# Will this change to a Trainium2 kernel pass its check?

The kernel runs 4 model parts in a row (falcon, t5enc, olmo, t5dec) on the 8 cores of one Trainium2 chip. It is written with Tile and Bass and kept as a source tree under src/, which a build step joins into one file. The check builds it, runs it in the instruction-level simulator with the race detector on, and compares the outputs with a reference. The source before the change passes.

## The change

~~~diff
--- a/src/common/constants.py
+++ b/src/common/constants.py
@@ -13,7 +13,7 @@
         self.nc, self.arena, self.at = nc, arena, TOP
         self.ident = self._tile("ident", [P, P], BF)
         self.identf = self._tile("identf", [P, P], F32)
-        self.minus_half = self._tile("minus_half", [P, 2], F32)
+        self.minus_half = self._tile("minus_half", [P, 8], F32)
         self.masks = self._tile("masks", [P, 4 * P], BF)
         self.zeros = self.masks[:, 0:P]
         self.causal = self.masks[:, 3 * P : 4 * P]
--- a/src/common/handover.py
+++ b/src/common/handover.py
@@ -3,8 +3,9 @@
 from src.common.hw import CW
 from src.common.routes import share
 class Handed:
-    def __init__(self, tiles, own=None, arrival=None):
+    def __init__(self, tiles, own=None, arrival=None, sums=(), landings=()):
         self.tiles, self.own, self.arrival = [flat(t) for t in tiles], own, arrival
+        self.sums, self.landings = sums, landings
 def columns_to_all(ex, name, dst, src, settle=None):
     ex.gather(name, dst, src, settle=settle, **COLUMNS)
 def rows_to_all(ex, name, dst, src):
--- a/src/common/norms.py
+++ b/src/common/norms.py
@@ -18,8 +18,8 @@
     layer.nc.scalar.activation(out, sums, ACTF.Ln, scale=scale, bias=eps)
     layer.nc.scalar.activation(out, out, ACTF.Exp, scale=-0.5)
 def split_in_two(engine, out, x):
-    engine.tensor_copy(out[:, 0:1], x)
-    engine.tensor_tensor(out[:, 1:2], x, out[:, 0:1], ALU.subtract)
+    engine.tensor_copy(out[:, :, 0], x)
+    engine.tensor_tensor(out[:, :, 1], x, out[:, :, 0], ALU.subtract)
 def column_to_rows(layer, bank, summands, identity, out):
     for n, column in enumerate(summands):
         lhsT, last = column.broadcast_to([column.shape[0], P]), n == len(summands) - 1
--- a/src/falcon/layer.py
+++ b/src/falcon/layer.py
@@ -6,7 +6,7 @@
 from src.falcon.attention import plan_attention, plan_exchange_mix
 from src.falcon.config import DC, NB, NS
 from src.falcon.constants import plan_constants, plan_zero_scores
-from src.falcon.mlp import plan_down, plan_load_w_down, plan_load_w_up, plan_up
+from src.falcon.mlp import plan_base, plan_down, plan_load_w_down, plan_load_w_up, plan_up
 from src.falcon.oproj import plan_ln2, plan_loads_o, plan_o_proj
 from src.falcon.output import handed, make_output_tiles, plan_output
 from src.falcon.plan import PLAN, SLOTS_DOWN, SLOTS_UP
@@ -52,17 +52,19 @@
         plan_load_w_down(self, 2, mixed, 1.8)
         plan_load_w_down(self, 3, self.up_read[3][0:1], 1.9)
         plan_load_w_down(self, 0, self.up_read[3][1:2], 2.0)
+        self.base = [plan_base(self, s, mixed) for s in range(NS)]
         self.plan.run()
     def exchange_down(self):
         recv = (self.at("recv", [P, 3, DC], BF, f"recv{s}", plus=s * 3 * KB) for s in range(NS))
         self.recv = self.lands(*recv)
         make_output_tiles(self)
         return self.block(SLOTS_DOWN)
-    def down(self):
-        self.down_steps = Steps(self.tc, "down", SUMMED)
+    def down(self, beside):
+        self.down_steps, self.summed = Steps(self.tc, "down", SUMMED), {}
         for s in range(NS):
             for lo, width, ready in plan_down(self, s):
                 plan_output(self, s, lo, width, ready)
+        beside(self)
         self.plan.run()
         return handed(self)
 
--- a/src/falcon/mlp.py
+++ b/src/falcon/mlp.py
@@ -56,6 +56,7 @@
         )
     deps = [*k.hid_ready[s], *k.ready_down[i]]
     summed = k.op(f"{tag}.{i}.{lo}", {"pe": (mm_us(width, KF), section)}, deps, 50 + s, tag, opens=tag_of)
+    k.summed.setdefault((s, i), summed)
     a = k.op(f"{tag}.{i}.{lo}.copy", {"act": (act_us(width), lambda: None)}, [summed], 9, closes=[summed])
     landed = k.recv[s][:, i - 1, cut]
     plan = lambda rank: [(ALL_ENGINES if i == 1 else NEAR_ENGINES, part[:], [(rank ^ i, landed)])]
@@ -77,10 +78,12 @@
     final = lambda: plus(k, k.own[s][:, cut], acc[:, :width], rest[:, cut])
     deps = [prev, *(got[c] for c in range(lo, lo + width, P))]
     return k.op(f"{tag}.final{lo}", {"dve": (0.1 + dve_us(width), final)}, deps, 5, tag, closes=[first])
-def plan_down(k, s):
+def plan_base(k, s, after):
     rest = k.at("rest", [P, DC], F32, f"rest{s}", plus=s * 2 * KB)
     add = lambda: plus(k, rest[:], k.x2[s][:], k.b_down[:])
-    base = k.op(f"down{s}.base", {"dve": (0.6, add)}, [k.hid_ready[s][0]], 50 + s, f"down{s}")
+    return rest, k.op(f"down{s}.base", {"dve": (0.6, add)}, [k.hid_ready[s][0], *after], 50 + s, f"down{s}")
+def plan_down(k, s):
+    rest, base = k.base[s]
     got, done = {c: base for c in range(0, DC, P)}, []
     for n, (i, lo, width) in enumerate(down_order(s)):
         tag_of = ("acc", "s0", "acc", "s1")[n % 4]
--- a/src/falcon/output.py
+++ b/src/falcon/output.py
@@ -1,33 +1,57 @@
-from src.common.arena import KB
+from src.common.arena import KB, flat
+from src.common.exchange import ROWS
 from src.common.handover import Handed, columns_to_all
-from src.common.hw import BF, P
+from src.common.hw import ACTF, BF, F32, P, tokens
+from src.common.planner import Later, mm_us
+from src.common.products import evacuate, transpose_blocks
 from src.common.routes import ALL_ENGINES, FAR_ENGINES, FAR_TWO_HOPS, NEAR_ENGINES
 from src.falcon.config import DC, HANDED, NS
 def make_output_tiles(k):
-    places = [("w_o", 0), ("w_o", 8 * KB), ("mix_in", 0), ("mix_in", 8 * KB)]
-    tiles = (k.at(place, [P, 8, DC], BF, f"y{s}", plus=plus) for s, (place, plus) in zip(range(NS), places))
-    k.gathered = k.lands(*tiles)
-    k.own = [k.at("mix_src", [P, DC], BF, f"own{s}", plus=s * KB) for s in range(HANDED)]
-    k.own.append(k.gathered[HANDED][:, 0, :])
+    places = (("w_o", 0), ("w_o", 8 * KB), ("mix_in", 0), ("mix_in", 8 * KB))
+    tiles = [k.at(place, [P, 8, DC], BF, f"y{s}", plus=plus) for s, (place, plus) in enumerate(places)]
+    k.handed, k.rows = tiles[:HANDED], [k.tile(f"rows{s}", [P, 8, DC]) for s in range(HANDED)] + tiles[HANDED:]
+    k.own = [t[:, 0, :] for t in k.rows]
+    k.own_t = [k.at("own_t", [P, 4, P], BF, f"own_t{s}", plus=s * KB) for s in range(HANDED)]
+    k.sums_in = [k.at("sums_in", [8, P], F32, f"sums_in{s}", plus=s * KB // 2) for s in range(HANDED)]
+    k.sums_row = k.tile("sums_row", [1, HANDED, P], F32, place="ln2_xn")
+    k.lands(*k.handed, *k.rows, *k.sums_in)
 def handed(k):
-    return Handed([k.gathered[i // 2][:, 4 * (i % 2) : 4 * (i % 2) + 4, :] for i in range(2 * HANDED)])
+    tiles = [k.handed[i // 2][:, 4 * (i % 2) : 4 * (i % 2) + 4, :] for i in range(2 * HANDED)]
+    return Handed(tiles, sums=k.sums_in, landings=k.handed)
+def plan_handed(k, s, ready):
+    tag, own_t = f"y{s}", k.own_t[s]
+    turned = Later(lambda: k.bank("pv", (P, 4, P), BF, name="y_t"))
+    summed = Later(lambda: k.bank("pv", (1, P), F32, name="y_ss"))
+    sq, row = k.at("squares", [P, 4, P], BF, f"squares{s}"), k.sums_row[:, s, :]
+    squares = lambda: k.nc.scalar.activation(out=sq[:], in_=turned[:], func=ACTF.Square)
+    def sums():
+        k.products(summed.open()[:], ((k.consts.ones[:, 0:1], sq[:, f, :]) for f in range(4)))
+    turn = lambda: transpose_blocks(k, turned.open(), [k.own[s][:, tokens(f)] for f in range(4)])
+    a = k.op(f"{tag}.turn", {"pe": (mm_us(P, 4), turn)}, [ready], 4, tag, opens="pv")
+    b = k.op(f"{tag}.copy", {"dve": (0.45, lambda: evacuate(k, "dve", own_t[:], turned[:]))}, [a], 4, tag)
+    c = k.op(f"{tag}.squares", {"act": (0.65, squares)}, [b], 4, tag, closes=[a])
+    d = k.op(f"{tag}.sums", {"pe": (mm_us(P, 4), sums)}, [c], 4, tag, opens="pv")
+    e = k.op(f"{tag}.row", {"act": (0.3, lambda: evacuate(k, "act", row, summed[:]))}, [d], 4, tag, closes=[d])
+    send_x = lambda: columns_to_all(k.ex, tag, k.handed[s][:], flat(own_t), settle="y")
+    sent = k.send(f"{tag}.send", send_x, [b], 5, 6.0)
+    send_sums = lambda: k.ex.gather(f"sums{s}", k.sums_in[s][:], row, settle="y", **ROWS)
+    return k.send(f"{tag}.send_sums", send_sums, [e, sent], 5, 6.0)
 def plan_output(k, s, lo, width, ready):
-    cut, tile = slice(lo, lo + width), k.gathered[s]
-    if s < HANDED:
-        send = lambda: columns_to_all(k.ex, f"y{s}", tile[:], k.own[s][:], settle="y")
-    else:
-        small = width <= P
-        near, far = (NEAR_ENGINES, FAR_TWO_HOPS) if small else (ALL_ENGINES, FAR_ENGINES)
-        lanes = [(), ALL_ENGINES, near, near, FAR_ENGINES, FAR_ENGINES, far, far]
-        pieces = [(slice(0, width), tile[:, 0, cut])]
-        send = lambda: k.ex.to_rank0(("out", lo), tile[:, :, cut], pieces, ((1, 8),), lanes=lanes, settle="all")
+    cut, tile = slice(lo, lo + width), k.rows[s]
+    small = width <= P
+    near, far = (NEAR_ENGINES, FAR_TWO_HOPS) if small else (ALL_ENGINES, FAR_ENGINES)
+    lanes = [(), ALL_ENGINES, near, near, FAR_ENGINES, FAR_ENGINES, far, far]
+    pieces = [(slice(0, width), tile[:, 0, cut])]
+    send = lambda: k.ex.to_rank0(("out", s, lo), tile[:, :, cut], pieces, ((1, 8),), lanes=lanes, settle="all")
     def store():
         for g in range(2):
             row = (2 * s + g) * P
             dst = k.out[row : row + P, :].rearrange("p (c n) -> p c n", c=4)[:, :, cut]
             k.store(dst, tile[:, 4 * g : 4 * g + 4, cut])
-    a = k.send(f"gather{s}.{lo}", send, [ready], 5, 4.0 if s == HANDED else 6.0)
-    if s == HANDED - 1:
-        k.settle("settle_y", "y", a, 6.0, 8.5)
+    if s < HANDED:
+        sent = plan_handed(k, s, ready)
+        if s == HANDED - 1:
+            k.settle("settle_y", "y", sent, 6.0, 8.5)
+    a = k.send(f"gather{s}.{lo}", send, [ready], 5.5, 4.0 if s == HANDED else 6.0)
     k.op(f"store{s}.{lo}", {"sp": (1.0, store)}, [a], 60, f"store{s}")
 
--- a/src/falcon/plan.py
+++ b/src/falcon/plan.py
@@ -1,5 +1,5 @@
 from src.common.arena import Plan
-from src.falcon.config import DC, NS
+from src.falcon.config import DC, HANDED, NS
 PLACES = dict(
     w_up0=0, w_up1=16,
     x_late=0,
@@ -11,12 +11,13 @@
     mix_src=88,
     x=92, xn=100, h=108, w_qkv=124, v=148, ka=153, qa=161, pt=169, mix=181, junk=182,
     w_up2=92, w_up3=108, w_down1=124, w_down2=140, recv=156, part=168, rest=181,
+    rows0=116, rows1=76, rows2=84, squares=180, own_t=201, sums_in=204,
 )
 SHELVES = ((189, 201),)
 RINGS = dict(acc=(0, 1), s0=(2,), s1=(7,), st=(3,), pv=(5, 6))
 PLAN = Plan(PLACES, SHELVES, RINGS)
 SLOTS_UP = 2 * 2 + 3 * NS + 2
-SLOTS_DOWN = 18 + 5 + 2
+SLOTS_DOWN = 18 + 3 * HANDED + 2 + 2
 def down_order(s):
     if s < NS - 1:
         return [(i, 0, DC) for i in (1, 2, 3, 0)]
--- a/src/olmo/layer.py
+++ b/src/olmo/layer.py
@@ -169,7 +169,6 @@
         rows0 = self.tile("rows0", [P, CW])
         norm_and_add(self, 0, 0, rows0[:])
         rows_to_all(self.ex, "x", self.x_next, rows0[:])
-        load_more(self.ex.last_send)
         self.ex.settle("part")
         self.store(self.out[0:P, :], self.x_next)
         begin_next(1)
@@ -179,6 +178,7 @@
         fold_partials(self, fo)
         square_rows(self, fo[:], 1)
         norm_and_add(self, 1, 4, self.rows1[:, 0, :])
+        load_more(self.ex.arrived["x"])
         rows_to_rank0(self)
         return Handed([self.x_next], arrival=self.ex.arrived["x"])
 
--- a/src/olmo/plan.py
+++ b/src/olmo/plan.py
@@ -9,11 +9,11 @@
     "prob0": 20, "prob1": 21, "qh0": 23, "kh0": 23.5, "qh1": 24, "kh1": 24.5,
     "x2T": 20, **{f"hT{m}": 28 + m / 2 for m in range(FT)}, "yn0": 188, "yn1": 192,
     **{f"part{i}_{n}": 188 + 4 * i + n for i in range(NT) for n in range(4)},
-    "mix_all0": 32, "mix_all1": 36, "y_all0": 40, "y_all1": 44.125, "y_own0": 48.25, "y_own1": 48.78125, "ssq_all": 49.5,
+    "mix_all0": 32, "mix_all1": 36, "y_all0": 40, "y_all1": 91, "y_own0": 85.75, "y_own1": 86.28125, "ssq_all": 200,
     "xT": 58, **{f"{name}{i}": 66 + 4 * i + n for n, name in enumerate(TABLES) for i in range(NT)},
     "wd0": 58, "wd1": 66, "wd2": 148, "wd3": 196,
-    "grow": 87, "gm8": 88.5, "ang4": 89, "comb": 90, "rep8": 90.53125, "sel4": 90.78125,
-    "wo0": 91, "wo1": 81.75, "late": 96, "sums": 100,
+    "grow": 44.0625, "gm8": 45.5625, "ang4": 46.0625, "comb": 47.0625, "rep8": 47.59375, "sel4": 47.84375,
+    "wo0": 87, "wo1": 81.75, "late": 96, "sums": 100,
     **{f"w{name}{n}": at + 4 * j for n, at in enumerate((50, 124, 132, 140, 96, 104)) for j, name in enumerate("gu")},
     "wg6": 116, "wu6": 156,
 }
--- a/src/schedule.py
+++ b/src/schedule.py
@@ -25,7 +25,7 @@
         falcon.attention_and_up()
     t5enc.load_first()
     with falcon.exchange_down():
-        x = falcon.down()
+        x = falcon.down(t5enc.beside)
     with stage("t5enc.start"):
         t5enc.start(x)
     with t5enc.exchange():
--- a/src/t5dec/plan.py
+++ b/src/t5dec/plan.py
@@ -11,7 +11,7 @@
     **{f"{name}{n}": 177.5 + 0.5 * (3 * n + i) for n in range(5) for i, name in enumerate(("gs", "gl", "us"))},
     **{f"mem{n}": 136 + 4 * n for n in range(OWN_TILES)}, "wg2": 136, "wu2": 141, "wg3": 146, "wu3": 151,
     **{f"wd{n}": 156 + 2.5 * n for n in range(4)},
-    "g_a_row": 84, "g_c_row": 84, "g_m_row": 84.5,
+    "g_a_row": 144, "g_c_row": 84, "g_m_row": 84.5,
     "mix1_all": 0, "u1_all": 4, "mix2_all": 8, "u2_all": 12, "outg": 16, "hid_all": 74,
     "kT": 28, "hT": 40, "v": 44,
 }
@@ -40,7 +40,7 @@
 def down(st, parts):
     return [weight(st, f"wd{n}", [P, 5, CW], "w_down", cut=slice(5 * n, 5 * n + 5)) for n in parts]
 def first_loads(st):
-    return row(st, "g_a", D) + memory(st, 0) + square(st, "wck") + memory(st, 1) + square(st, "wq")
+    return memory(st, 0) + square(st, "wck") + memory(st, 1) + square(st, "wq") + row(st, "g_a", D)
 def key_value_loads(st):
     return square(st, "wk") + square(st, "wv")
 def more_loads(st):
--- a/src/t5enc/config.py
+++ b/src/t5enc/config.py
@@ -21,18 +21,17 @@
         "w_down": (None, ALL8),
     }
 START = """
-    B1 T0 U0 B1 T1 U1 B1 K0 T2 R0 K1 E0 R1 U2 E1 T3 K2 R2 E2 U3 T4 K3 R3 U4 E3 T5 K4 R4 K5 E4 U5
-    R5 E5 Q0 V0
+    U0 K0 K1 R0 R1 E0 E1 K2 R2 E2 K3 R3 E3 K4 R4 E4 K5 R5 E5 Q0 V0
 """
 ATTENTION = """
     S0 Q2 S1 Q1 P0 V5 S2 V1 P1 V4 S3 V3 P2 S4 V2 P3 S5 A0 Q3 A1 N0 P4 M0 A2 P5 S6 Q4 S7 A3 N1
-    Q5 P6 M1 S8 A4 Y0 P7 A5 S9 N2 O0 P8 A6 X0 S10 H1 A7 M2 N3 P9 S11 O1
+    Q5 P6 M1 S8 A4 P7 A5 S9 N2 O0 P8 A6 H1 X0 S10 A7 M2 N3 P9 S11 O1
 """
 HAND_OVER = """
-    A8 M3 A9 N4 P10 Y3 P11 X1 M4 A10 A11 F0.0 N5 O2 O3 M5
+    A8 M3 A9 N4 P10 P11 X1 M4 A10 A11 F0.0 N5 O2 O3 M5
 """
 FEED_FORWARD = """
-    F0.1 X2 F0.2 F0.3 X3 O4 O5 X4 F0.4 X5 I0 Z0 G1 Z1 G2 Z2 L1 G3 Z3 D0 D1 W0 W1 L0 G4
+    F0.1 X2 F0.2 F0.3 X3 O4 O5 X4 F0.4 X5 I0 Z0 G1 Z1 G2 Z2 G3 Z3 L1 D0 D1 W0 W1 L0 G4
 """
 LATE = "Z4 D2 G5 Z5 L2 L3"
 LATE_ROWS = ((4, 0, 256), (5, 0, 128), (3, 0, 128), (5, 128, 256), (3, 128, 256))
--- a/src/t5enc/ffn.py
+++ b/src/t5enc/ffn.py
@@ -30,7 +30,7 @@
 def ffn_unit(e, i):
     banks, rb2, s = [e.next_bank() for _ in range(NF)], e.rb2[i % 2], e.ffn_steps
     done = {
-        s.at("products", NF): [e.w_g, e.w_u, e.xy[i]],
+        s.at("products", NF): [e.w_g, e.w_u, e.x_tiles[i // 2]],
         s.at("scaled", NF): [*banks, rb2],
         s.at("gated", NF): [],
         s.at("multiplied", NF): [*e.gu, *e.gl, e.hid[i % N_SEND]],
@@ -77,6 +77,6 @@
         return
     seen = [out_view(e, i)] + [hid_view(e, i)] * (i < HANDED)
     if i == 0:
-        seen += [mix_view(e, n) for n in range(NT)] + [t[:] for t in (*e.xy, *e.ssq)]
+        seen += [mix_view(e, n) for n in range(NT)] + [t[:] for t in e.ssq]
     let_sync_see(e, seen, one_by_one=True)
 
--- a/src/t5enc/layer.py
+++ b/src/t5enc/layer.py
@@ -1,10 +1,9 @@
-from src.common.arena import Ring, view
-from src.common.constants import zero_one
+from src.common.arena import Ring, flat
+from src.common.constants import mark, zero_one
 from src.common.exchange import COLUMNS
 from src.common.handover import Handed, own_columns
-from src.common.hw import CW, F32, KD, P, tokens
+from src.common.hw import ALU, CW, P, tokens
 from src.common.order import let_sync_see, run
-from src.common.products import keep_warm
 from src.common.program import Layer
 from src.common.sections import GATED, Steps
 from src.common.softmax import exponents
@@ -13,12 +12,12 @@
     ATTENTION, DH, FEED_FORWARD, HANDED, HAND_OVER, LATE, LATE_ROWS, NF, NT, START,
 )
 from src.t5enc.ffn import down, ffn_unit, ffn_up, send_hid, send_out, store_out
-from src.t5enc.oproj import ffn_columns, ffn_row, ffn_stats, project_o, residual_t, send_xy
+from src.t5enc.oproj import ffn_columns, ffn_row, ffn_stats, project_o, send_xy
 from src.t5enc.plan import (
     O_BANK, PLAN, PT_BANKS, RINGS, SCRATCH, SLOTS, S_BANKS, ZONE, attention_tiles, bias_loads, down_loads,
-    LATE_HID, exchange_tiles, first_tiles, gain_loads, hid_view, mix_view, out_view, qkv_loads, up_loads,
+    LATE_HID, exchange_tiles, first_tiles, gain_loads, hid_view, mix_view, out_view, qkv_loads, up_loads, xy_view,
 )
-from src.t5enc.qkv import first_k, project_qk, project_v, row_broadcast, row_stats, scale_qk, transpose_x
+from src.t5enc.qkv import plan_gains, project_qk, project_v, row_broadcast, row_stats
 class Encoder(Layer):
     def __init__(self, program, ins, out):
         super().__init__(program, ins, out, PLAN)
@@ -35,9 +34,15 @@
         with self.nc.allow_non_contiguous_dma(reason="256 gains, 2 per partition"):
             self.stream(gain_loads(self), together=True, name="t5enc_gains")
         self.stream(qkv_loads(self), name="t5enc_qkv")
+        self.consts.make_late()
+        self.nc.gpsimd.memset(self.of_die[:], 1.0)
+        for base, step in ((0, 1), (3, -1)):
+            mark(self, self.of_die[:], base=base, pattern=[[-4 * step, 2]], step=step, value=0.0, compare=ALU.is_ge)
+    def beside(self, plan):
+        plan_gains(self, plan)
     def start(self, x):
-        self.x = x.tiles
-        attention_tiles(self)
+        self.xt, self.sums = [t.rearrange("p (k t) -> p k t", t=P) for t in x.tiles], x.sums
+        attention_tiles(self, x.landings)
         self.use_banks("start")
         self._constants()
         exponents(self, self.junk[:, 0:1], self.consts.ident[:, 0:1])
@@ -48,7 +53,7 @@
     def exchange(self):
         self.lands(*(mix_view(self, i) for i in range(2)))
         self.lands(self.zone[:, ZONE // 2 - 16 :], self.scratch[:, SCRATCH // 2 - 16 :])
-        self.lands(*self.xy, *self.ssq, self.own_rows)
+        self.lands(*self.x_tiles, *self.ssq, self.own_rows)
         return self.block(SLOTS)
     def attention(self):
         self.pt_bank, self.o_bank = [self.bank(n) for n in PT_BANKS], self.bank(O_BANK)
@@ -82,35 +87,22 @@
             store_out(self, i)
     def _constants(self):
         nc = self.nc
-        self.consts.make_late()
         for col in self.ssqcol:
             nc.vector.memset(col[:], 0.0)
         nc.vector.memset(self.v[:, :, :, DH : DH + 1], 1.0)
-        nc.vector.tensor_copy(self.g_af[:], self.g_a[:])
     def _late_constants(self):
         nc = self.nc
         for i in range(NT):
-            own_columns(self, "gpsimd", self.xs[:, i, :], self.x[i])
+            own_columns(self, "gpsimd", self.xres[:, :, tokens(i)], flat(self.xt[i]))
         for ssq in self.ssq:
             nc.gpsimd.memset(ssq[:], 0.0)
         zero_one(self, self.flip, base=1 - P, pattern=[[1, P]], step=1)
     def _start_steps(self):
-        evacs, first = [], []
-        def project_k(i):
-            if i == 0:
-                first.extend(self.next_bank() for _ in range(2))
-                first_k(self, first, 0, KD // 2)
-            elif i == 1:
-                first_k(self, first, KD // 2, KD)
-                evacs.extend(lambda n=n, bank=bank: scale_qk(self, 1, n, bank) for n, bank in enumerate(first))
-            else:
-                evacs.append(project_qk(self, 1, i))
+        evacs = []
         return {
-            "B": lambda n: keep_warm(self, view(self.next_bank(), 0, [4, P], F32), n),
-            "T": lambda i: transpose_x(self, i),
-            "U": lambda i: row_stats(self, i),
+            "U": lambda _: row_stats(self),
             "R": lambda i: row_broadcast(self, self.split[:, 2 * i : 2 * i + 2], self.rb[:, tokens(i)]),
-            "K": project_k,
+            "K": lambda i: evacs.append(project_qk(self, 1, i)),
             "E": lambda i: evacs.pop(0)(),
             "Q": lambda i: project_qk(self, 0, i)(),
             "V": lambda b: project_v(self, b)(),
@@ -126,7 +118,6 @@
             "N": lambda i: normalize(self, i),
             "M": lambda i: send_mix(self, i),
             "H": lambda i: self.arrive("mix", i, [mix_view(self, i)], hold=True),
-            "Y": lambda i: residual_t(self, i),
             "V": lambda b: project_v(self, b)(),
             "Q": lambda i: project_qk(self, 0, i)(),
             "O": lambda i: project_o(self, i),
@@ -155,7 +146,7 @@
             if i + 1 < NT:
                 ffn_stats(self, i + 1)
             if i == 2:
-                self.arrive("xy", NT - 1, [self.xy[NT - 1]], hold=True)
+                self.arrive("xy", NT - 1, [xy_view(self, NT - 1)], hold=True)
         def dn(i):
             down(self, i, 0, CW)
             send_out(self, i, 0, CW)
--- a/src/t5enc/oproj.py
+++ b/src/t5enc/oproj.py
@@ -1,14 +1,8 @@
 from src.common.hw import ACTF, ALU, P, tokens
-from src.common.products import evacuate, plus, transpose_blocks
+from src.common.products import evacuate, plus
 from src.t5enc.config import NT
 from src.t5enc.plan import N_XY, SSQ_GROUPS, mix_view, slots, ssq_group, ssq_view, xy_view
-from src.t5enc.qkv import blocks_of, row_broadcast, rstd_of, two_halves
-def residual_t(e, i):
-    view = blocks_of(e.next_bank(), 6)
-    blocks = [e.xs[:, i + k, tokens(m)] for m in range(2) for k in range(3)]
-    transpose_blocks(e, view, blocks)
-    out = e.xres[:, :, i * P : (i + 3) * P].rearrange("p m (k t) -> p m k t", t=P)
-    e.nc.vector.tensor_copy(out, view.rearrange("p (m k) t -> p m k t", m=2))
+from src.t5enc.qkv import row_broadcast, rstd_of, two_halves
 def project_o(e, i):
     nc, bank = e.nc, e.next_bank()
     e.project(two_halves(bank), e.w_o, slots(mix_view(e, i)))
@@ -22,7 +16,7 @@
     nc = e.nc
     e.spread("xy", i, xy_view(e, i), e.xyp[i % N_XY][:])
     if i < NT - 1:
-        e.arrive("xy", i, [e.xy[i]])
+        e.arrive("xy", i, [xy_view(e, i)])
     sq, bank = e.sq[i % N_XY], e.next_bank()
     e.products(bank[:, 0:1], ((sq[:, tokens(m)], e.consts.ones[:, 0:1]) for m in range(2)))
     n = ssq_group(i)
--- a/src/t5enc/plan.py
+++ b/src/t5enc/plan.py
@@ -1,7 +1,7 @@
 from concourse import bass
 from src.common.arena import KB, Plan, flat, view
-from src.common.hw import CW, D, F32, KD, P
-from src.common.stream import Load, by_partition, by_tile, in_cuts
+from src.common.hw import CW, F32, KD, P
+from src.common.stream import Load, by_tile, in_cuts
 from src.t5enc.config import DH, FC, HANDED, HEADS, NB, NF, NT, STRIP, T
 N_SN, N_PB, N_PT = 2, 4, 8
 N_XY = 3
@@ -10,14 +10,14 @@
 SSQ_GROUPS = ((0,), (1,), (2, 3), (4, 5))
 N_OUT = 4
 PLACES = {
-    **{f"xy{i}": 32 + 4 * i for i in range(NT)},
     "w_k": 92, "w_q": 100, "w_v": 108, "w_d": 96, "ssq_in0": 92, "ssq_in1": 92.5, "ssq_in2": 93, "ssq_in3": 94,
     "zone": 116, "late_zone": 140.03125, "scratch": 164,
-    "w_u": 0, "kt": 20, "qt": 23, "rb": 26, "xs": 29, "w_g": 56,
+    "w_u": 0, "kt": 20, "qt": 23, "rb": 26, "w_g": 56,
     **{f"bias{h}": 76 + 2.75 * h for h in range(HEADS)},
-    "junk": 87, "mixq0": 87, "mixq1": 87.5, "mixt0": 88, "mixt1": 88.5,
+    "mixq0": 87, "mixq1": 87.5, "mixt0": 88, "mixt1": 88.5,
     "xyp0": 89, "xyp1": 89.5, "xyp2": 90, "sq0": 90.5, "sq1": 91, "sq2": 91.5,
     "w_o": 188, "v": 196, "xres": 199.0625, "own_rows": 204.5,
+    "g_af": 200.59375, "of_die": 200.65625, "g_rows": 200.6875, "g_m": 205.5,
     **{f"hid{n}": 76 + 1.25 * n for n in range(N_SEND)}, **{f"outp{n}": 79.75 + 0.5 * n for n in range(N_OUT)},
     **{f"gu{n}": 81.75 + 0.5 * n for n in range(N_GU)}, **{f"gl{n}": 83.25 + 0.25 * n for n in range(N_GU)},
     **{f"rb2_{n}": 84 + 0.5 * n for n in range(2)}, **{f"sst{n}": 95 + 0.5 * n for n in range(2)},
@@ -40,7 +40,7 @@
     zone, at = (e.late_zone, HID * i) if i < 2 else (e.zone, 4 * KB * (i - 2))
     return view(zone, at, [8, 2 * P])
 def xy_view(e, i):
-    return e.xy[i][:].rearrange("p (r c) -> p r c", r=8)
+    return view(flat(e.x_tiles[i // 2]), 4 * KB * (i % 2), [8, CW])
 def hid_view(e, i):
     return view(e.zone if i // 2 % 2 else e.late_zone, HID * (i % 2), [8, NF * P])
 def out_view(e, i):
@@ -53,24 +53,25 @@
     return view[:, :, SSQ_GROUPS[n].index(i), :]
 def first_tiles(e):
     e.w_qkv = e.tiles(("w_q", "w_k", "w_v"), [P, KD, CW])
-    e.tile("g_a", [P, KD])
+    e.tile("g_rows", [KD, P])
     e.tile("g_m", [P, 2])
-def attention_tiles(e):
+    e.tile("g_af", [P, KD], F32)
+    e.tile("of_die", [8, 2], F32)
+def attention_tiles(e, x_tiles):
     e.make(dict(zone=[ZONE // 2], late_zone=[LATE_ZONE // 2], scratch=[SCRATCH // 2]))
-    e.xt, e.xyraw = view(e.zone, 0, [KD, T]), view(e.late_zone, XYRAW_O, [2, T])
+    e.x_tiles, e.xyraw = x_tiles, view(e.late_zone, XYRAW_O, [2, T])
     e.bias = e.numbered("bias", HEADS, [P, STRIP])
     e.make(dict(
-        junk=[D], xs=[NT, CW], qt=[2, T], kt=[2, T], v=[NT, HEADS, DH + 1], xres=[2, T], w_o=[KD, CW], w_g=[KD, FC],
+        junk=[P], qt=[2, T], kt=[2, T], v=[NT, HEADS, DH + 1], xres=[2, T], w_o=[KD, CW], w_g=[KD, FC],
         w_u=[KD, FC], flip=[P], split=[2 * NT], split2=[2 * NT],
     ))
     e.make(dict(
-        rb=[T], g_af=[KD], ssx=[NT], rstd=[NT], ssq2=[8 * NT], rstd2=[NT], nmax=[2 * 2 * NT],
+        rb=[T], ssx=[NT], rstd=[NT], ssq2=[8 * NT], rstd2=[NT], nmax=[2 * 2 * NT],
         rinv=[NT * HEADS],
     ), F32)
     e.ssqcol = e.numbered("ssqcol", 2, [P, 32])
     e.ssqrow = [e.tile(f"ssqrow{n}", [P, 32 * len(group)]) for n, group in enumerate(SSQ_GROUPS)]
 def exchange_tiles(e):
-    e.xy = e.numbered("xy", NT, [P, 16 * P])
     e.ssq = [e.tile(f"ssq_in{n}", [P, 8 * 32 * len(group)]) for n, group in enumerate(SSQ_GROUPS)]
     e.mixq, e.mixt = e.numbered("mixq", 2, [P, CW]), e.numbered("mixt", 2, [P, 2 * P])
     e.xyp, e.sq = e.numbered("xyp", N_XY, [P, 2 * P]), e.numbered("sq", N_XY, [P, 2 * P])
@@ -82,9 +83,9 @@
     e.tile("own_rows", [P, HANDED, CW])
 def gain_loads(e):
     columns = e.ins["g_m"][:].rearrange("(m p) -> p m", p=P)
-    return [Load(e.g_a, e.ins["g_a"][:].rearrange("(p j) -> p j", p=P)), Load(e.g_m, columns)]
+    return [Load(e.g_rows, e.ins["g_a"][:].rearrange("(k p) -> k p", p=P)), Load(e.g_m, columns)]
 def qkv_loads(e):
-    w = [Load(t, by_partition(e.ins[m][:, :])) for t, m in zip(e.w_qkv, ("w_q", "w_k", "w_v"))]
+    w = [Load(t, by_tile(e.ins[m][:, :])) for t, m in zip(e.w_qkv, ("w_q", "w_k", "w_v"))]
     return [w[1], w[0], w[2]]
 def bias_loads(e):
     return [Load(e.bias[h], bass.AP(e.ins["pos_bias"], h * NB, [[1, P], [1, STRIP]])) for h in range(HEADS)]
--- a/src/t5enc/qkv.py
+++ b/src/t5enc/qkv.py
@@ -1,23 +1,34 @@
 from concourse import bass
 from src.common.arena import view
-from src.common.hw import ALU, CW, D, F32, KD, P, tokens
-from src.common.norms import column_to_rows, inv_sqrt, split_in_two, square_sums
-from src.common.products import evacuate, onto_columns, onto_tokens, times_rows, transpose_gained
+from src.common.hw import ALU, BF, CW, D, F32, KD, P, tokens
+from src.common.norms import column_to_rows, inv_sqrt, split_in_two, sums_over_ranks
+from src.common.planner import Later
+from src.common.products import evacuate, onto_tokens, times_rows
 from src.t5enc.config import DH, EPS, HEADS
 def two_halves(bank):
     return view(bank, 0, [2, P], bank.dtype)
 def blocks_of(bank, n=8):
     return view(bank, 0, [n, P])
-def transpose_x(e, i):
-    banks, out = [blocks_of(e.next_bank()) for _ in range(2)], e.xt[:, :, tokens(i)]
-    transpose_gained(e, banks, out, e.x[i], e.g_a, e.g_af, acts=4 if i < 2 else 2)
-def rstd_of(e, ssq, rstd, split=None):
+def plan_gains(e, k):
+    turned = Later(lambda: k.bank("pv", (P, KD), BF, name="t5enc_gains"))
+    turn = lambda: e.nc.tensor.transpose(turned.open()[:], e.g_rows[:], e.consts.ident[:KD, :KD])
+    a = k.op("t5enc.turn_gains", {"pe": (0.1, turn)}, [k.summed[1, 1]], 60, opens="pv")
+    copy = lambda: e.nc.vector.tensor_copy(e.g_af[:], turned[:])
+    b = k.op("t5enc.gains", {"dve": (0.1, copy)}, [a], 60, closes=[a])
+    for w, after in zip((e.w_qkv[1], e.w_qkv[0], e.w_qkv[2]), (k.summed[1, 2], k.summed[2, 1], k.summed[2, 3])):
+        for n in range(KD):
+            part, gain = w[:, n, :], e.g_af[:, n : n + 1]
+            scale = lambda part=part, gain=gain: evacuate(e, "act", part, part, gain=gain)
+            k.op(f"t5enc.gain{n}", {"act": (0.4, scale)}, [b, after], 70, "t5enc.gains")
+def rstd_of(e, ssq, rstd, split):
     inv_sqrt(e, rstd, ssq, 1.0 / D, EPS, engine=e.nc.gpsimd)
-    if split is not None:
-        split_in_two(e.nc.gpsimd, split, rstd)
-def row_stats(e, i):
-    square_sums(e, e.ssx[:, i : i + 1], e.x[i], e.junk[:])
-    rstd_of(e, e.ssx[:, i : i + 1], e.rstd[:, i : i + 1], e.split[:, 2 * i : 2 * i + 2])
+    split_in_two(e.nc.gpsimd, split.rearrange("p (i n) -> p i n", n=2), rstd)
+def row_stats(e):
+    bank = e.next_bank()
+    for n, sums in enumerate(e.sums):
+        sums_over_ranks(e, bank[:, 2 * n : 2 * n + 2], sums[:], e.of_die[:])
+    e.nc.vector.tensor_copy(e.ssx[:], bank[:, 0 : 2 * len(e.sums)])
+    rstd_of(e, e.ssx[:], e.rstd[:], e.split[:])
 def row_broadcast(e, split, out_row):
     summands = [split[:, n : n + 1] for n in range(2)]
     column_to_rows(e, e.next_bank()[:, 0:P], summands, e.consts.ident[:], out_row)
@@ -26,7 +37,7 @@
     return bass.AP(ap.tensor, ap.offset + (n - 1) * step, [*outer, [-step, n]])
 def project_qk(e, which, i):
     bank = e.next_bank()
-    e.project(two_halves(bank), e.w_qkv[which], e.xt[:, :, tokens(i)])
+    e.project(two_halves(bank), e.w_qkv[which], e.xt[i])
     return lambda: scale_qk(e, which, i, bank)
 def scale_qk(e, which, i, bank):
     out, ps = (e.qt, e.kt)[which][:, :, tokens(i)], two_halves(bank)
@@ -35,16 +46,9 @@
         e.nc.vector.scalar_tensor_tensor(out, backwards(ps), 0.125, backwards(rb), ALU.mult, ALU.mult)
     else:
         times_rows(e, out, ps, e.rb[:, tokens(i)])
-def first_k(e, banks, lo, hi):
-    for k0 in range(lo, hi, 4):
-        for i, bank in enumerate(banks):
-            for m in range(2):
-                pairs = onto_columns(e.w_qkv[1], e.xt[:, :, tokens(i)], m, range(k0, k0 + 4))
-                first, last = k0 == 0 and m == 0, k0 + 4 == KD and m == 1
-                e.products(bank[:, tokens(m)], pairs, first=first, last=last, skip_group_check=True)
 def project_v(e, b):
     bank = e.next_bank()
-    e.products(bank[:, 0:CW], onto_tokens(e.xt[:, :, tokens(b)], e.w_qkv[2]))
+    e.products(bank[:, 0:CW], onto_tokens(e.xt[b], e.w_qkv[2]))
     heads = view(bank, 0, [HEADS, DH], F32)
     return lambda: evacuate(e, "dve", e.v[:, b, :, 0:DH], heads, gain=e.rstd[:, b : b + 1])
 
~~~

## Review

In PLACES of src/t5enc/plan.py the diff adds g_af, of_die, g_rows and g_m as fixed places and drops xs, xy and junk. This read of that file asks which other tiles keep places in the table, which shelves remain, and whether the new places at 200.59375 to 205.5 meet v, xres, own_rows or a shelf.

~~~text
$ cat -n src/t5enc/plan.py | sed -n '1,80p'
1	from concourse import bass
2	from src.common.arena import KB, Plan, flat, view
3	from src.common.hw import CW, D, F32, KD, P
4	from src.common.stream import Load, by_partition, by_tile, in_cuts
5	from src.t5enc.config import DH, FC, HANDED, HEADS, NB, NF, NT, STRIP, T
6	N_SN, N_PB, N_PT = 2, 4, 8
7	N_XY = 3
8	N_GU = 3
9	N_SEND = 3
10	SSQ_GROUPS = ((0,), (1,), (2, 3), (4, 5))
11	N_OUT = 4
12	PLACES = {
13	    **{f"xy{i}": 32 + 4 * i for i in range(NT)},
14	    "w_k": 92, "w_q": 100, "w_v": 108, "w_d": 96, "ssq_in0": 92, "ssq_in1": 92.5, "ssq_in2": 93, "ssq_in3": 94,
15	    "zone": 116, "late_zone": 140.03125, "scratch": 164,
16	    "w_u": 0, "kt": 20, "qt": 23, "rb": 26, "xs": 29, "w_g": 56,
17	    **{f"bias{h}": 76 + 2.75 * h for h in range(HEADS)},
18	    "junk": 87, "mixq0": 87, "mixq1": 87.5, "mixt0": 88, "mixt1": 88.5,
19	    "xyp0": 89, "xyp1": 89.5, "xyp2": 90, "sq0": 90.5, "sq1": 91, "sq2": 91.5,
20	    "w_o": 188, "v": 196, "xres": 199.0625, "own_rows": 204.5,
21	    **{f"hid{n}": 76 + 1.25 * n for n in range(N_SEND)}, **{f"outp{n}": 79.75 + 0.5 * n for n in range(N_OUT)},
22	    **{f"gu{n}": 81.75 + 0.5 * n for n in range(N_GU)}, **{f"gl{n}": 83.25 + 0.25 * n for n in range(N_GU)},
23	    **{f"rb2_{n}": 84 + 0.5 * n for n in range(2)}, **{f"sst{n}": 95 + 0.5 * n for n in range(2)},
24	}
25	SHELVES = ((202.0625, 204.5),)
26	PLAN = Plan(PLACES, SHELVES)
27	RINGS = dict(start=(3, 4, 5, 6, 7, 0, 1, 2), attention=(3,), hand_over=(4, 5, 6, 7, 3), feed_forward=range(8))
28	PT_BANKS, O_BANK, S_BANKS = (0, 1), 2, (4, 6)
29	ZONE, LATE_ZONE, HID, XYRAW_O = 24 * KB + 32, 23 * KB, 10 * KB, 20 * KB
30	SN_O = OUT_O = 0
31	PB_O = SN_O + N_SN * T * 4
32	PT_O = PB_O + N_PB * T * 2
33	SCRATCH = PT_O + N_PT * T * 2
34	LATE_HID = (NT - 2, NT - 1)
35	LATE_SLOTS = len(LATE_HID) + NT - HANDED + 3
36	SLOTS = 3 * NT - len(LATE_HID) + len(SSQ_GROUPS) + 2 * HANDED + 2
37	def slots(landed):
38	    return flat(landed).rearrange("p (k t) -> p k t", t=P)
39	def mix_view(e, i):
40	    zone, at = (e.late_zone, HID * i) if i < 2 else (e.zone, 4 * KB * (i - 2))
41	    return view(zone, at, [8, 2 * P])
42	def xy_view(e, i):
43	    return e.xy[i][:].rearrange("p (r c) -> p r c", r=8)
44	def hid_view(e, i):
45	    return view(e.zone if i // 2 % 2 else e.late_zone, HID * (i % 2), [8, NF * P])
46	def out_view(e, i):
47	    return view(e.scratch, OUT_O + 4096 * i, [8, CW])
48	def ssq_group(i):
49	    return next(n for n, group in enumerate(SSQ_GROUPS) if i in group)
50	def ssq_view(e, i):
51	    n = ssq_group(i)
52	    view = e.ssq[n][:].rearrange("p (r k c) -> p r k c", r=8, c=32)
53	    return view[:, :, SSQ_GROUPS[n].index(i), :]
54	def first_tiles(e):
55	    e.w_qkv = e.tiles(("w_q", "w_k", "w_v"), [P, KD, CW])
56	    e.tile("g_a", [P, KD])
57	    e.tile("g_m", [P, 2])
58	def attention_tiles(e):
59	    e.make(dict(zone=[ZONE // 2], late_zone=[LATE_ZONE // 2], scratch=[SCRATCH // 2]))
60	    e.xt, e.xyraw = view(e.zone, 0, [KD, T]), view(e.late_zone, XYRAW_O, [2, T])
61	    e.bias = e.numbered("bias", HEADS, [P, STRIP])
62	    e.make(dict(
63	        junk=[D], xs=[NT, CW], qt=[2, T], kt=[2, T], v=[NT, HEADS, DH + 1], xres=[2, T], w_o=[KD, CW], w_g=[KD, FC],
64	        w_u=[KD, FC], flip=[P], split=[2 * NT], split2=[2 * NT],
65	    ))
66	    e.make(dict(
67	        rb=[T], g_af=[KD], ssx=[NT], rstd=[NT], ssq2=[8 * NT], rstd2=[NT], nmax=[2 * 2 * NT],
68	        rinv=[NT * HEADS],
69	    ), F32)
70	    e.ssqcol = e.numbered("ssqcol", 2, [P, 32])
71	    e.ssqrow = [e.tile(f"ssqrow{n}", [P, 32 * len(group)]) for n, group in enumerate(SSQ_GROUPS)]
72	def exchange_tiles(e):
73	    e.xy = e.numbered("xy", NT, [P, 16 * P])
74	    e.ssq = [e.tile(f"ssq_in{n}", [P, 8 * 32 * len(group)]) for n, group in enumerate(SSQ_GROUPS)]
75	    e.mixq, e.mixt = e.numbered("mixq", 2, [P, CW]), e.numbered("mixt", 2, [P, 2 * P])
76	    e.xyp, e.sq = e.numbered("xyp", N_XY, [P, 2 * P]), e.numbered("sq", N_XY, [P, 2 * P])
77	    e.tile("w_d", [P, 8 * NF, CW])
78	    e.gu, e.gl = e.numbered("gu", N_GU, [P, 2 * P]), e.numbered("gl", N_GU, [P, P])
79	    e.rb2 = e.numbered("rb2_", 2, [P, P], F32)
80	    e.hid, e.outp = e.numbered("hid", N_SEND, [P, NF * P]), e.numbered("outp", N_OUT, [P, CW])
~~~

That read showed xres at 199.0625 and a shelf of 202.0625 to 204.5 that the diff leaves alone; it also showed own_rows at 204.5, but not which tiles of other parts lie at 200 to 205.5. The hunk puts g_af, of_die and g_rows at 200.59 to 200.94, so xres may share bytes with them, and own_t and sums_in of Falcon with the shelf. The file imports Plan from src/common/arena.py: how are overlapping places and shelf slots ordered?

~~~text
$ cat -n src/common/arena.py | sed -n '1,80p'
1	from src.common.hw import BF, F32, P, size_of, width
2	KB = 1024
3	SBUF_BYTES = 212_832
4	CONST_BYTES = 2_112
5	TOP = SBUF_BYTES - CONST_BYTES
6	BANKS, BANK_BYTES = 8, 2048
7	LINE = 32
8	def at_kb(kb):
9	    at = int(kb * KB)
10	    assert at == kb * KB and at % LINE == 0, kb
11	    return at
12	def lines(size):
13	    return -(-size // LINE) * LINE
14	class Arena:
15	    def __init__(self, sbuf, psum):
16	        self.sbuf, self.psum, self.rooms = sbuf, psum, []
17	    def tile(self, name, shape, dtype, at, limit=TOP):
18	        size = width(shape, dtype)
19	        assert 0 <= at and at + size <= limit, f"{name}: {at} + {size} is beyond {limit}"
20	        return self.sbuf.tile(list(shape), dtype, name=name, offset=at)
21	    def bank(self, index, shape=(P, 512), dtype=F32, name="bank"):
22	        assert 0 <= index and index * BANK_BYTES + width(shape, dtype) <= BANKS * BANK_BYTES, (name, index)
23	        return self.psum.tile(list(shape), dtype, name=name, offset=index * BANK_BYTES)
24	    def close(self):
25	        for room in self.rooms:
26	            stale = room.places.keys() - room.taken
27	            assert not stale, f"places that nobody took: {sorted(stale)}"
28	class Ring:
29	    def __init__(self, members):
30	        self.members, self.turn = list(members), -1
31	    def next(self):
32	        self.turn = (self.turn + 1) % len(self.members)
33	        return self.members[self.turn]
34	class Plan:
35	    def __init__(self, places, shelves=(), rings=None):
36	        self.places, self.shelves, self.rings = places, shelves, rings or {}
37	        for lo, hi in shelves:
38	            assert at_kb(lo) < at_kb(hi) <= TOP, (lo, hi)
39	class Room:
40	    def __init__(self, arena, plan):
41	        self.arena, self.plan, self.places = arena, plan, plan.places
42	        self.shelves = [[at_kb(lo), at_kb(hi)] for lo, hi in plan.shelves]
43	        self.rings = {name: Ring(banks) for name, banks in plan.rings.items()}
44	        self.shelved, self.turns, self.taken = {}, {}, set()
45	        arena.rooms.append(self)
46	    def _shelve(self, name, size):
47	        for shelf in self.shelves:
48	            if shelf[0] + size <= shelf[1]:
49	                shelf[0] += size
50	                return shelf[0] - size
51	        raise AssertionError(f"no shelf has {size} bytes for {name}: {self.shelves}")
52	    def tile(self, name, shape, dtype=BF, *, place=None, plus=0, bufs=1):
53	        size, key = lines(width(shape, dtype)), place or name
54	        self.taken.add(key)
55	        if key in self.places:
56	            at = at_kb(self.places[key]) + plus
57	            for lo, hi in self.plan.shelves:
58	                assert at + bufs * size <= at_kb(lo) or at >= at_kb(hi), f"{name} reaches into the shelf {lo}..{hi}"
59	        else:
60	            if key not in self.shelved:
61	                self.shelved[key] = self._shelve(key, bufs * size)
62	            at = self.shelved[key]
63	        if bufs > 1:
64	            at += self.turns.setdefault(key, Ring(range(bufs))).next() * size
65	        return self.arena.tile(name, shape, dtype, at)
66	    def bank(self, key, shape=(P, 512), dtype=F32, name=None):
67	        index = self.rings[key].next() if key in self.rings else key
68	        return self.arena.bank(index, shape, dtype, name or f"bank{index}")
69	def view(tile, offset, shape, dtype=BF):
70	    unit, size = size_of(tile.dtype), width([P, *shape], dtype)
71	    assert offset % unit == 0 and size % unit == 0, (offset, size)
72	    part = tile[:, offset // unit : (offset + size) // unit]
73	    if dtype != tile.dtype:
74	        part = part.bitcast(dtype)
75	    if len(shape) == 1:
76	        return part
77	    names = "abcd"[: len(shape)]
78	    return part.rearrange(f"p ({' '.join(names)}) -> p {' '.join(names)}", **dict(zip(names[1:], shape[1:])))
79	def flat(ap, keep=1):
80	    names = "abcdef"[: len(ap.shape)]
~~~

The arena hands an explicit offset straight to sbuf.tile and packs shelf slots in call order, and at close it refuses places nobody took. xres then covers of_die, which row_stats in the diff still reads. From the sbuf.tile call at arena line 20: where does the library decide what an overlapping tile does to an older one?

~~~text
$ grep -rnE 'overlap|released tile|def release|def tile\(' lib/concourse
(library or docs, not printed)
~~~

The grep did not decide it; it pointed to lib/concourse/tile_rust.pyi at lines 111 and 174, where the pool's tile and release are declared. Reading from line 104 there asks whether a tile at an explicit offset waits for, replaces or shares with an older tile over the same bytes, which decides xres over g_af, of_die and g_rows.

~~~text
$ cat -n lib/concourse/tile_rust.pyi | sed -n '104,182p'
(library or docs, not printed)
~~~

The stub showed just the signature with an optional offset, not the rule. The docs have pages on Tile: what happens when a tile is placed by offset over bytes of an older tile, and what does a later access through the older tile do, as the matmul over of_die in the diff's row_stats would?

~~~text
$ grep -rnE 'offset=|at an offset|same bytes|manual|overlap' docs
(library or docs, not printed)
~~~

The grep pointed to docs/trainium-docs/programming-models/02-tile.md lines 48-91: tiles with offsets may overlap, a tile's first write is held back until whatever was written before in that space has been used for the last time, and the build ends in a deadlock if a single instruction both reads a tile and writes a second one lying over it. What exactly counts as earlier, and what becomes of an old tile used after the newer tile's first write?

~~~text
$ cat -n docs/trainium-docs/programming-models/02-tile.md | sed -n '46,68p'
(library or docs, not printed)
~~~

The docs page showed that overlap is ordered by first write: the newer tile's first write waits for the last use of tiles written earlier on its bytes, and a tile written before tc.block and used inside deadlocks against another on its bytes that is written inside. Hazards: xres over of_die; rows0-rows2, own_t, sums_in, rest and squares of the Falcon hunk; x_tiles reused for xy. Which Falcon tiles lie at 0-16, 76-92, 116-124 and 180-205.5 besides the new ones?

~~~text
$ cat -n src/falcon/plan.py | sed -n '1,50p'
1	from src.common.arena import Plan
2	from src.falcon.config import DC, NS
3	PLACES = dict(
4	    w_up0=0, w_up1=16,
5	    x_late=0,
6	    h_in=16,
7	    w_o=32,
8	    mix_in=48,
9	    h2=64,
10	    x2=80,
11	    mix_src=88,
12	    x=92, xn=100, h=108, w_qkv=124, v=148, ka=153, qa=161, pt=169, mix=181, junk=182,
13	    w_up2=92, w_up3=108, w_down1=124, w_down2=140, recv=156, part=168, rest=181,
14	)
15	SHELVES = ((189, 201),)
16	RINGS = dict(acc=(0, 1), s0=(2,), s1=(7,), st=(3,), pv=(5, 6))
17	PLAN = Plan(PLACES, SHELVES, RINGS)
18	SLOTS_UP = 2 * 2 + 3 * NS + 2
19	SLOTS_DOWN = 18 + 5 + 2
20	def down_order(s):
21	    if s < NS - 1:
22	        return [(i, 0, DC) for i in (1, 2, 3, 0)]
23	    others = lambda lo, n: [(i, lo, n) for i in (1, 2, 3)]
24	    return [*others(0, 256), *others(256, 128), *others(384, 128), (0, 0, 256), (0, 256, 256)]
~~~

Falcon's table showed h2 at 64, x2 at 80, mix_src at 88, w_up3 at 108, part at 168 and a shelf of 189 to 201, which covers the new t5enc places 200.59375 to 200.9375. The hunk also sets sums_row at place ln2_xn. How full is Falcon's shelf, how large is ln2_xn, and who else reads x2 and h2 bytes?

~~~text
$ grep -rnE '\btile\(|tiles\(|\.at\(|numbered\(|make\(|self\.block|= dict\(|HANDED =|NS,|NS =|\bx2\b|\bh2\b|F32\)' src/falcon
src/falcon/config.py:5:NS = 4
src/falcon/config.py:12:HANDED = 3
src/falcon/output.py:6:def make_output_tiles(k):
src/falcon/output.py:8:    tiles = (k.at(place, [P, 8, DC], BF, f"y{s}", plus=plus) for s, (place, plus) in zip(range(NS), places))
src/falcon/output.py:10:    k.own = [k.at("mix_src", [P, DC], BF, f"own{s}", plus=s * KB) for s in range(HANDED)]
src/falcon/layer.py:21:        slots = lambda place, shape: (self.at(place, shape, BF, f"{place}_{s}", plus=s * 4 * KB) for s in range(NS))
src/falcon/layer.py:22:        self.h_mid = self.lands(self.at("h", [P, 8, KD // 4 * P], BF, "h_mid", plus=8 * KB))
src/falcon/layer.py:23:        self.h_in = self.lands(self.at("h_in", [P, 8, KD // 2 * P], BF, "h_in"))
src/falcon/layer.py:25:        self.h2 = self.lands(*slots("h2", [P, 4, 4, P]))
src/falcon/layer.py:26:        self.st2 = self.lands(*self.numbered("st2_", NS, [P, 4, 6], F32))
src/falcon/layer.py:27:        return self.block(SLOTS_UP)
src/falcon/layer.py:35:        self.junk = Unread(self.tc, [self.at("junk", [P, 512], BF, f"junk{n}", plus=n * KB) for n in range(2)])
src/falcon/layer.py:36:        mix_src = [self.at("mix_src", [P, 2, 2, P], BF, f"mix_src{s}", plus=s * KB) for s in range(NS)]
src/falcon/layer.py:49:                after.append(self.settle(f"settle_h2_{s - 1}", "h2", self.h2_in[s - 1], 8.0, 8.5))
src/falcon/layer.py:57:        recv = (self.at("recv", [P, 3, DC], BF, f"recv{s}", plus=s * 3 * KB) for s in range(NS))
src/falcon/layer.py:59:        make_output_tiles(self)
src/falcon/layer.py:60:        return self.block(SLOTS_DOWN)
src/falcon/mlp.py:14:    k.w_up[q], k.ready_up[q] = k.load_tiles(place, place, 0.5, [P, 4, 512], sources, deps, prio, pace)
src/falcon/mlp.py:19:    k.w_down[i], k.ready_down[i] = k.load_tiles(place, f"w_down{i}", 0.5, [P, 4, DC], sources, deps, prio, pace)
src/falcon/mlp.py:23:        hid = k.tile("hid0", [P, KF, P], BF)
src/falcon/mlp.py:25:        hid = k.at("h2", [P, KF, P], BF, f"hid{s}", plus=(s - 1) * 4 * KB)
src/falcon/mlp.py:31:            k.products(acc.opened()[:, f, :], ((w(d), k.h2[s][:, d // 4, d % 4, :]) for d in range(KD)))
src/falcon/mlp.py:49:    part = k.at("part", [P, width], BF, f"part{s}_{i}_{lo}", plus=((3 * s + i - 1) * DC + lo) * 2)
src/falcon/mlp.py:52:        done = {steps.at("copied", 1): [part, t], steps.at("products", 1): [k.hid[s], *k.w_down[i]]}
src/falcon/mlp.py:81:    rest = k.at("rest", [P, DC], F32, f"rest{s}", plus=s * 2 * KB)
src/falcon/mlp.py:82:    add = lambda: plus(k, rest[:], k.x2[s][:], k.b_down[:])
src/falcon/constants.py:17:    raw = k.tile("ga_ba_raw", [P, 2, KD], BF)
src/falcon/constants.py:18:    ab = k.tile("ga_ba", [P, 2, KD], F32)
src/falcon/constants.py:26:        own = k.tile("ga_ba_" + tag, [P, 2, n], F32)
src/falcon/constants.py:38:    raw = k.tile("rows_" + names[0], [sum(count), P], BF)
src/falcon/constants.py:39:    out = k.tile("cols_" + names[0], [P, sum(count)], F32)
src/falcon/constants.py:57:    k.ka = k.at("ka", [P, 2, 2, T], BF, "ka")
src/falcon/constants.py:58:    k.qa = k.at("qa", [P, 2, 2, T], BF, "qa")
src/falcon/constants.py:71:    k.mask_t = k.tile("mask_t", [P, P], BF)
src/falcon/constants.py:72:    slope = k.tile("slope", [P, HC], BF)
src/falcon/constants.py:73:    k.m_cols = [k.tile(f"m_cols{n}", [P, 2, P], BF) for n in range(2)]
src/falcon/constants.py:99:    col = k.tile("aux_c_sb", [P, 2], F32)
src/falcon/plan.py:3:PLACES = dict(
src/falcon/plan.py:9:    h2=64,
src/falcon/plan.py:10:    x2=80,
(74 lines in all)
~~~

The lines gave x2 read by the moved base, hid0 on the shelf, hid1-3 inside h2 up to 76, part ending at 180 (12 slots of 1 KB from 168), where squares begins; ln2_xn and the full shelf fill were cut off. Where are ln2_xn, split_in_two, minus_half, rstd_of, last_send and junk used across src, given that the diff touches each name or its use?

~~~text
$ grep -rnE 'split_in_two\(|minus_half|ln2_xn|def own_columns|last_send|def make_late|[ke]\.tile\(f?"|junk\[|b_down|rstd_of\(|_late_constants\(' src
src/common/handover.py:14:def own_columns(layer, engine, dst, tile):
src/common/constants.py:16:        self.minus_half = self._tile("minus_half", [P, 2], F32)
src/common/constants.py:28:        self.nc.gpsimd.memset(self.minus_half[:], -0.5)
src/common/constants.py:32:    def make_late(self):
src/common/exchange.py:91:    def last_send(self):
src/common/norms.py:10:def power_minus_half(layer, out, x):
src/common/norms.py:12:    return layer.nc.gpsimd.tensor_tensor(out, x, layer.consts.minus_half[0:rows, 0:n], ALU.pow)
src/common/norms.py:16:    return power_minus_half(layer, out, tmp)
src/common/norms.py:20:def split_in_two(engine, out, x):
src/t5dec/layer.py:41:        self.stream(loads, behind=self.ex.last_send, desc=BUSY, name="t5dec_up")
src/olmo/layer.py:151:        load_more(self.ex.last_send)
src/olmo/layer.py:172:        load_more(self.ex.last_send)
src/olmo/plan.py:82:def make_late_matrices(s):
src/olmo/oproj.py:17:        square_sums(s, ys[:, YC + c : YC + c + 1], ps[c][:], junk[:])
src/falcon/config.py:20:        "w_down": (DIE, None), "b_down": (DIE,),
src/falcon/mlp.py:23:        hid = k.tile("hid0", [P, KF, P], BF)
src/falcon/mlp.py:82:    add = lambda: plus(k, rest[:], k.x2[s][:], k.b_down[:])
src/falcon/constants.py:17:    raw = k.tile("ga_ba_raw", [P, 2, KD], BF)
src/falcon/constants.py:18:    ab = k.tile("ga_ba", [P, 2, KD], F32)
src/falcon/constants.py:26:        own = k.tile("ga_ba_" + tag, [P, 2, n], F32)
src/falcon/constants.py:38:    raw = k.tile("rows_" + names[0], [sum(count), P], BF)
src/falcon/constants.py:39:    out = k.tile("cols_" + names[0], [P, sum(count)], F32)
src/falcon/constants.py:71:    k.mask_t = k.tile("mask_t", [P, P], BF)
src/falcon/constants.py:72:    slope = k.tile("slope", [P, HC], BF)
src/falcon/constants.py:73:    k.m_cols = [k.tile(f"m_cols{n}", [P, 2, P], BF) for n in range(2)]
src/falcon/constants.py:99:    col = k.tile("aux_c_sb", [P, 2], F32)
src/falcon/attention.py:11:    m8a = k.tile("m8a", [P, HC], F32, bufs=2)
src/falcon/attention.py:33:                            k, junk[:, :n], s[e][:, :n], mask, m8[:, h : h + 1], scale=1.0, start=start, op=ALU.max
src/falcon/attention.py:67:    m8 = k.tile("m8", [P, HC], F32, bufs=2)
src/falcon/attention.py:97:        rec = k.tile("rec", [P, HC], F32, bufs=2)
src/falcon/ln1.py:3:from src.common.norms import mean_and_eps, power_minus_half
src/falcon/ln1.py:13:    second = lambda: power_minus_half(k, out[:], ve[:])
src/falcon/ln1.py:17:    st = k.tile("ln1_st", [P, 4, 6], F32, bufs=2)
src/falcon/ln1.py:18:    mv = k.tile("ln1_mv", [P, 2], F32, bufs=2)
src/falcon/oproj.py:18:    k.b_down = k.tile("b_down", [P, DC], BF)
src/falcon/oproj.py:20:        return [on_all(b_o, k.ins["b_o"][:]), on_all(k.b_down, k.ins["b_down"][:])]
src/falcon/oproj.py:54:    mv = k.tile("ln2_mv", [P, 2], F32, bufs=2)
src/falcon/oproj.py:57:    xn = k.tile("ln2_xn", [P, DC], BF, bufs=2)
src/t5enc/layer.py:43:        exponents(self, self.junk[:, 0:1], self.consts.ident[:, 0:1])
src/t5enc/layer.py:47:        self._late_constants()
(52 lines in all)
~~~

The grep gave ln2_xn as two slots of 1 KB from src/falcon/oproj.py line 57, so the 1536 bytes of sums_row fit; it showed no split_in_two caller in olmo or t5dec before its cut. The layer hunk now makes xy land in x_tiles, which project_qk, project_v and own_columns still read. In which order do start, _late_constants, exchange and the attention steps run?

~~~text
$ cat -n src/t5enc/layer.py | sed -n '21,100p'
21	from src.t5enc.qkv import first_k, project_qk, project_v, row_broadcast, row_stats, scale_qk, transpose_x
22	class Encoder(Layer):
23	    def __init__(self, program, ins, out):
24	        super().__init__(program, ins, out, PLAN)
25	        self.ffn_steps = Steps(self.tc, "ffn", GATED)
26	    def use_banks(self, phase, tiles=None):
27	        tiles = tiles or {n: self.bank(n) for n in range(8) if n in RINGS[phase]}
28	        self.next_bank = Ring(tiles[n] for n in RINGS[phase]).next
29	    def spread(self, kind, i, dst, src, settle=None):
30	        self.ex.broadcast((kind, i), dst, src, settle=settle, **COLUMNS)
31	    def arrive(self, kind, i, tiles, hold=False):
32	        return self.ex.arrive((kind, i), tiles, hold=hold)
33	    def load_first(self):
34	        first_tiles(self)
35	        with self.nc.allow_non_contiguous_dma(reason="256 gains, 2 per partition"):
36	            self.stream(gain_loads(self), together=True, name="t5enc_gains")
37	        self.stream(qkv_loads(self), name="t5enc_qkv")
38	    def start(self, x):
39	        self.x = x.tiles
40	        attention_tiles(self)
41	        self.use_banks("start")
42	        self._constants()
43	        exponents(self, self.junk[:, 0:1], self.consts.ident[:, 0:1])
44	        self.stream([*bias_loads(self), *up_loads(self)], name="t5enc_up")
45	        run(START, self._start_steps())
46	        exchange_tiles(self)
47	        self._late_constants()
48	    def exchange(self):
49	        self.lands(*(mix_view(self, i) for i in range(2)))
50	        self.lands(self.zone[:, ZONE // 2 - 16 :], self.scratch[:, SCRATCH // 2 - 16 :])
51	        self.lands(*self.xy, *self.ssq, self.own_rows)
52	        return self.block(SLOTS)
53	    def attention(self):
54	        self.pt_bank, self.o_bank = [self.bank(n) for n in PT_BANKS], self.bank(O_BANK)
55	        self.use_banks("attention")
56	        self.s = [self.bank(n, (P, 1024)) for n in S_BANKS]
57	        run(ATTENTION, self._attention_steps())
58	    def feed_forward(self, *load_next):
59	        self.load_next, self.hid_ex = load_next, {}
60	        banks = [self.bank(n) for n in range(8)]
61	        self.pt_bank, self.o_bank = [banks[n] for n in PT_BANKS], banks[O_BANK]
62	        steps = self._attention_steps() | self._feed_forward_steps()
63	        self.use_banks("hand_over", banks)
64	        run(HAND_OVER, steps)
65	        self.use_banks("feed_forward", banks)
66	        run(FEED_FORWARD, steps)
67	        return Handed([out_view(self, i) for i in range(HANDED)], own=self.own_rows)
68	    def late_landings(self):
69	        return [*(hid_view(self, i) for i in LATE_HID), *(out_view(self, i) for i in range(HANDED, NT))]
70	    def late(self, ex):
71	        self.ex = ex
72	        run(LATE, self._feed_forward_steps())
73	    def late_rows(self, n, bank):
74	        i, lo, hi = LATE_ROWS[n]
75	        with self.nc.named_scope("t5enc.late_rows"):
76	            down(self, i, lo, hi, self.bank(bank))
77	            send_out(self, i, lo, hi)
78	        if n == len(LATE_ROWS) - 1:
79	            let_sync_see(self, [hid_view(self, i) for i in range(HANDED, NT)], one_by_one=True)
80	    def store_late_rows(self):
81	        for i in range(HANDED, NT):
82	            store_out(self, i)
83	    def _constants(self):
84	        nc = self.nc
85	        self.consts.make_late()
86	        for col in self.ssqcol:
87	            nc.vector.memset(col[:], 0.0)
88	        nc.vector.memset(self.v[:, :, :, DH : DH + 1], 1.0)
89	        nc.vector.tensor_copy(self.g_af[:], self.g_a[:])
90	    def _late_constants(self):
91	        nc = self.nc
92	        for i in range(NT):
93	            own_columns(self, "gpsimd", self.xs[:, i, :], self.x[i])
94	        for ssq in self.ssq:
95	            nc.gpsimd.memset(ssq[:], 0.0)
96	        zero_one(self, self.flip, base=1 - P, pattern=[[1, P]], step=1)
97	    def _start_steps(self):
98	        evacs, first = [], []
99	        def project_k(i):
100	            if i == 0:
~~~

start runs attention_tiles, the U, K, Q, V steps, exchange_tiles and then _late_constants, so xres is first written after row_stats has read of_die; xy is then spread into x_tiles by the X steps, with X0 in ATTENTION now after H1. Remote xy bytes against local Q and V reads hang on arrive and broadcast of src/common/exchange.py: who waits there, on which engine, and what does hold do?

~~~text
$ grep -rnE 'def |wait|hold|gpsimd|sync\b|settle|arrived|last_send|critical' src/common/exchange.py
11:    def __init__(self, slot):
14:    def __init__(self, tc, cc, number):
17:        self.arrived = {}
18:    def slot(self, name):
22:    def share(self, name, other):
24:    def _owe(self, name, counts):
28:    def _group(self, name):
30:            self._groups[name] = Group(self.slot(("settle", name)))
32:    def _key(self, name):
34:    def covered(self, inst, name=None):
38:    def broadcast(self, name, dst, src, *, settle=None, **pattern):
39:        group = self._group(settle) if settle else None
45:            group.due[rank] += self.nc.gpsimd.remote_dma_broadcast_local_sem_inc
49:    def gather(self, name, dst, src, *, settle=None, **pattern):
50:        self.broadcast(name, dst, src, settle=settle, **pattern)
52:    def _post(self, arm, name, moves, group):
71:    def send(self, name, plan, *, settle=None, apart=False):
72:        group = self._group(settle) if settle else None
87:    def deliver(self, name, plan, tiles, **how):
91:    def last_send(self):
93:    def arrive(self, name, tiles, *, rank=None, hold=False):
98:        marker = self.cc.wait_inc(self.slot(name), count, acquire=[t[:] for t in tiles], block_collective=hold)
101:        self.arrived[name] = marker
103:    def settle(self, name):
113:                self.cc.wait_inc(group.slot, due[0], acquire_for_writing=every, block_collective=True)
117:                self.cc.wait_inc(
120:    def to_rank0(
121:        self, name, tile, pieces, cuts=((0, N_CORES),), *, store=None, own=False, lanes=None, settle=None,
126:        group = self._group(settle) if settle else None
144:    def close(self):
146:            self.settle(name)
147:        assert not self._due, f"never awaited: {self._due}"
150:def opened(program, slots, landings):
157:def gather_slots(ex, name, dst, src, settle=None):
158:    ex.gather(name, flat(dst), flat(src), settle=settle, **SPREAD)
~~~

The grep showed arrive as a wait_inc at line 98 that acquires its tiles and passes hold as block_collective, which holds back this collective's later sends until the count is reached, so X0 behind H1 is sent after mix 1 has arrived; settle acquires for writing at line 113. The diff passes the live x_tiles to lands: does opened at line 150 write a landing or merely acquire it, and what do arrive and settle count?

~~~text
$ cat -n src/common/exchange.py | sed -n '88,160p'
88	        self.send(name, plan, **how)
89	        self.arrive(name, tiles)
90	    @property
91	    def last_send(self):
92	        return self.cc.last_trigger
93	    def arrive(self, name, tiles, *, rank=None, hold=False):
94	        due = self._due[name]
95	        if rank is None:
96	            assert len({*due}) == 1 and due[0], (name, due)
97	        count = due[rank or 0]
98	        marker = self.cc.wait_inc(self.slot(name), count, acquire=[t[:] for t in tiles], block_collective=hold)
99	        if rank is None:
100	            del self._due[name]
101	        self.arrived[name] = marker
102	        return marker
103	    def settle(self, name):
104	        group = self._groups[name]
105	        due, sources = group.due, group.sources
106	        group.due, group.sources = [0] * N_CORES, [[] for _ in range(N_CORES)]
107	        if len({*due}) == 1:
108	            every = []
109	            for ap in (ap for one in sources for ap in one):
110	                if not any(ap is one for one in every):
111	                    every.append(ap)
112	            if due[0]:
113	                self.cc.wait_inc(group.slot, due[0], acquire_for_writing=every, block_collective=True)
114	            return
115	        for arm in arms(self.tc):
116	            if due[arm.rank]:
117	                self.cc.wait_inc(
118	                    group.slot, due[arm.rank], acquire_for_writing=sources[arm.rank], block_collective=True
119	                )
120	    def to_rank0(
121	        self, name, tile, pieces, cuts=((0, N_CORES),), *, store=None, own=False, lanes=None, settle=None,
122	        engines=(ENG.Pool,), last=True,
123	    ):
124	        slot_of = {rank: (name, n) for n, (lo, hi) in enumerate(cuts) for rank in range(lo, hi)}
125	        lanes = lanes or [engines_to(rank, 0) for rank in range(N_CORES)]
126	        group = self._group(settle) if settle else None
127	        senders = range(0 if own else 1, N_CORES)
128	        for rank in senders:
129	            self._owe(slot_of[rank], [(0, len(pieces) * len(lanes[rank]))])
130	            for _, src in pieces if group else ():
131	                group.due[rank] += len(lanes[rank])
132	                group.sources[rank].append(src)
133	        for arm in arms(self.tc, engines):
134	            for cols, src in pieces if arm.rank in senders else ():
135	                move = (lanes[arm.rank], src, [(0, tile[:, arm.rank, cols])])
136	                self._post(arm, slot_of[arm.rank], [move], group)
137	            for n, (lo, hi) in enumerate(cuts) if arm.rank == 0 and last else ():
138	                if any(self._due.get((name, n), ())):
139	                    self.arrive((name, n), [tile[:, lo:hi, :]], rank=0)
140	                if store:
141	                    store(lo, hi)
142	        for n in range(len(cuts)) if last else ():
143	            self._due.pop((name, n), None)
144	    def close(self):
145	        for name in self._groups:
146	            self.settle(name)
147	        assert not self._due, f"never awaited: {self._due}"
148	        assert next(self._free, None) is None, "more slots than names"
149	@contextmanager
150	def opened(program, slots, landings):
151	    tc = program.tc
152	    program.blocks += 1
153	    with tc.collective(replica_groups=WHOLE_CHIP, sems=slots, shared_outs=[t[:] for t in landings]) as cc:
154	        ex = Exchange(tc, cc, program.blocks)
155	        yield ex
156	        ex.close()
157	def gather_slots(ex, name, dst, src, settle=None):
158	    ex.gather(name, flat(dst), flat(src), settle=settle, **SPREAD)
~~~

Lines 149-153 showed that landings become shared_outs of the collective, with no write in the kernel's own code; arrive and settle count what sends owed, and line 148 refuses more slots than names. How the library treats a landing that is still read in the block, Falcon's total shelf fill, the dims of own_columns and the olmo and t5dec moves stay open. Does the changed kernel pass the check with those weighed as open?

## Verdict

1. Falcon now hands over transposed blocks and row sums; t5enc scales its weights and reuses the handed tiles for xy.
2. Shared bytes: xres (199.0625) covers of_die, g_af and g_rows. The Tile page holds a tile's first write back until whatever was written before in that space has been used for the last time; layer.py runs START, with U0 reading of_die, before _late_constants writes xres. Closed.
3. t5enc's shelf (202.0625-204.5) lies over own_t and sums_in. first_tiles now has fixed places, so none of its tiles is shelved there; junk is 256 bytes and likely fits. settle (exchange.py 113) acquires the sources for writing. Likely closed.
4. Falcon: squares at 180 starts where part ends (12 slots of 1 KB from 168); sums_row needs 1536 bytes, ln2_xn reserves two slots of 1 KB. The base now reads x2 before rows1 and rows2 land. Falcon's shelf tail under 200.59375 was not summed: open.
5. Slots: 18+9+2+2 likely matches parts, y, sums and out for three chunks, two last outs and two groups; line 148 refuses slots left over.
6. The heaviest risk is remote xy over x_tiles still read by Q and V. START and ATTENTION list those before M1, and X0 follows H1, whose hold sets block_collective (line 98). Likely ordered; shared_outs on live tiles is open.
7. own_columns and the olmo and t5dec moves are open, without a sign of failure. Most likely it passes.

Forecast: passes.

## The check

~~~text
tile_stack_falcon_t5_olmo_t5dec_b.py: 49 modules, 3315 lines
Relative error of output 0 in the simulator: 4.741e-03
Relative error of output 1 in the simulator: 6.374e-03
Relative error of output 2 in the simulator: 7.249e-03
Relative error of output 3 in the simulator: 8.222e-03
1 passed
~~~

## What the pass rests on

The result answers that the changed kernel passes. The candidate is the fixed place of g_m at 205.5: without it g_m falls on the shelf at 202.0625, inside own_t1 (201 plus 1 KB for s=1, 1 KB long). Where in src is g_m of t5enc last used, and is that after Falcon's down, where own_t1 is written?

~~~text
$ grep -rnE 'g_m\b|g_rows|of_die|ffn_columns|def ffn_|e\.tile\(|self\.tile\(' src/t5enc
src/t5enc/config.py:18:        "g_m": (ALL8,),
src/t5enc/layer.py:15:from src.t5enc.oproj import ffn_columns, ffn_row, ffn_stats, project_o, send_xy
src/t5enc/layer.py:38:        self.nc.gpsimd.memset(self.of_die[:], 1.0)
src/t5enc/layer.py:40:            mark(self, self.of_die[:], base=base, pattern=[[-4 * step, 2]], step=step, value=0.0, compare=ALU.is_ge)
src/t5enc/layer.py:130:                ffn_columns(self, 0)
src/t5enc/layer.py:139:                ffn_columns(self, 1)
src/t5enc/plan.py:20:    "g_af": 200.59375, "of_die": 200.65625, "g_rows": 200.6875, "g_m": 205.5,
src/t5enc/plan.py:56:    e.tile("g_rows", [KD, P])
src/t5enc/plan.py:57:    e.tile("g_m", [P, 2])
src/t5enc/plan.py:58:    e.tile("g_af", [P, KD], F32)
src/t5enc/plan.py:59:    e.tile("of_die", [8, 2], F32)
src/t5enc/plan.py:73:    e.ssqrow = [e.tile(f"ssqrow{n}", [P, 32 * len(group)]) for n, group in enumerate(SSQ_GROUPS)]
src/t5enc/plan.py:75:    e.ssq = [e.tile(f"ssq_in{n}", [P, 8 * 32 * len(group)]) for n, group in enumerate(SSQ_GROUPS)]
src/t5enc/plan.py:78:    e.tile("w_d", [P, 8 * NF, CW])
src/t5enc/plan.py:83:    e.tile("own_rows", [P, HANDED, CW])
src/t5enc/plan.py:85:    columns = e.ins["g_m"][:].rearrange("(m p) -> p m", p=P)
src/t5enc/plan.py:86:    return [Load(e.g_rows, e.ins["g_a"][:].rearrange("(k p) -> k p", p=P)), Load(e.g_m, columns)]
src/t5enc/ffn.py:8:from src.t5enc.oproj import ffn_columns
src/t5enc/ffn.py:23:def ffn_up(e, i, j):
src/t5enc/ffn.py:30:def ffn_unit(e, i):
src/t5enc/ffn.py:41:        hooks[2] = lambda: ffn_columns(e, i + 1)
src/t5enc/qkv.py:14:    turn = lambda: e.nc.tensor.transpose(turned.open()[:], e.g_rows[:], e.consts.ident[:KD, :KD])
src/t5enc/qkv.py:29:        sums_over_ranks(e, bank[:, 2 * n : 2 * n + 2], sums[:], e.of_die[:])
src/t5enc/oproj.py:13:        evacuate(e, "dve", pay, xy[:, m, :], gain=e.g_m[:, m : m + 1])
src/t5enc/oproj.py:30:def ffn_columns(e, i):
src/t5enc/oproj.py:33:def ffn_stats(e, i):
src/t5enc/oproj.py:41:def ffn_row(e, i):
~~~

The hunk of src/schedule.py shows load_first, unchanged, ahead of the exchange_down block of Falcon, with the start of t5enc behind it. This grep asks in which order the file calls load_first, exchange_down, down, start and feed_forward, which decides whether g_m is written before own_t1 and used after it.

~~~text
$ grep -rnE 'falcon|t5enc' src/schedule.py
1:from src.falcon.config import input_shard_spec as spec_falcon
2:from src.falcon.layer import Falcon
7:from src.t5enc.config import input_shard_spec as spec_t5enc
8:from src.t5enc.layer import Encoder
9:from src.t5enc.plan import LATE_SLOTS
11:    "falcon": (Falcon, spec_falcon),
12:    "t5enc": (Encoder, spec_t5enc),
22:    falcon, t5enc, olmo, t5dec = make_layers(program, ins, outs)
24:    with falcon.exchange_up():
25:        falcon.attention_and_up()
26:    t5enc.load_first()
27:    with falcon.exchange_down():
28:        x = falcon.down(t5enc.beside)
29:    with stage("t5enc.start"):
30:        t5enc.start(x)
31:    with t5enc.exchange():
32:        with stage("t5enc.attention"):
33:            t5enc.attention()
34:        with stage("t5enc.feed_forward"):
35:            x = t5enc.feed_forward(*olmo.early())
36:    with olmo.exchange(t5enc.late_landings(), LATE_SLOTS):
37:        with stage("t5enc.late"):
38:            t5enc.late(olmo.ex)
42:            olmo.attention(t5enc.late_rows)
44:            olmo.output_projection(t5enc.late_rows)
46:            olmo.hidden(store_late=t5enc.store_late_rows, load_next=t5dec.load_first)
~~~

The grep showed load_first at schedule.py line 26, Falcon's down at line 28 and feed_forward at line 35; g_m is read at oproj.py line 13 for the xy rows, after Falcon's hand-over. That answers that g_m is written before own_t1 and used after it. What does the check report when g_m loses its fixed place and falls to the shelf?

The fixed place 205.5 keeps g_m off the shelf that starts at 202.0625, where own_t1 lies (202 to 203). load_first writes g_m before Falcon's down writes own_t1, and oproj.py line 13 reads g_m for xy. Without the place, the first write of own_t1 must wait for the last use of g_m, which needs the blocks that own_t1 hands over. Tile's scheduler should find this cycle at the build and refuse the kernel as a deadlock over tile slots.

~~~diff
--- a/src/t5enc/plan.py
+++ b/src/t5enc/plan.py
@@ -17,7 +17,7 @@
     "mixq0": 87, "mixq1": 87.5, "mixt0": 88, "mixt1": 88.5,
     "xyp0": 89, "xyp1": 89.5, "xyp2": 90, "sq0": 90.5, "sq1": 91, "sq2": 91.5,
     "w_o": 188, "v": 196, "xres": 199.0625, "own_rows": 204.5,
-    "g_af": 200.59375, "of_die": 200.65625, "g_rows": 200.6875, "g_m": 205.5,
+    "g_af": 200.59375, "of_die": 200.65625, "g_rows": 200.6875,
     **{f"hid{n}": 76 + 1.25 * n for n in range(N_SEND)}, **{f"outp{n}": 79.75 + 0.5 * n for n in range(N_OUT)},
     **{f"gu{n}": 81.75 + 0.5 * n for n in range(N_GU)}, **{f"gl{n}": 83.25 + 0.25 * n for n in range(N_GU)},
     **{f"rb2_{n}": 84 + 0.5 * n for n in range(2)}, **{f"sst{n}": 95 + 0.5 * n for n in range(2)},
~~~

Likely a deadlock at the build: Tile's scheduler should report that own_t1, written on DVE in Falcon's down, waits for the slot that g_m holds; the simulator should never start.

~~~text
tile_stack_falcon_t5_olmo_t5dec_b.py: 49 modules, 3315 lines
E   concourse.bass_interp.DeadlockException: Deadlock detected!
E   Tile own_t1_6747 (needed by I-9194, InstTensorCopy from src/common/products.py:50) is waiting for a slot of tag 'offset=206848 bytes=1024 bufs=1 align_bytes=32' of pool 'arena' (bufs=1); live tiles on the bytes of that tag's free slots: g_m_6713.
E   If tiles on the same bytes must be live at the same time, give one of them other bytes, for example with offset= or a larger ring window.
Core 0 deadlocked waiting for tile slot own_t1_6747 (space=SB, bytes=131072, tag=Some("offset=206848 bytes=1024 bufs=1 align_bytes=32_arena_95")) in I-9194
(cores stuck: [0]; every core's waits and its program are in check.log)
1 failed
~~~

## Why

In src/t5enc/plan.py the changed kernel gives g_m the place 205.5, so it no longer falls to the shelf at 202.0625. load_first loads it before Falcon's down, and src/t5enc/oproj.py line 13 reads it for xy after the hand-over. own_t1, which down fills, holds 1024 bytes from offset 206848, or 202 KB. With that place removed, the build stopped in a deadlock: own_t1 waited for a slot whose bytes the live g_m held. The run isolates this one place; the order of xy behind the reads of x_tiles, the Falcon shelf's fill and the olmo and t5dec moves were not isolated. In these runs, g_m, loaded before Falcon's down and read after it, held on bytes apart from the tiles that down fills, and failed on those of own_t1.

Read before the verdict: src/t5enc/plan.py:1-80, src/common/arena.py:1-80, lib/concourse/tile_rust.pyi:104-182, docs/trainium-docs/programming-models/02-tile.md:46-68, src/falcon/plan.py:1-50, src/t5enc/layer.py:21-100, src/common/exchange.py:88-160.
